# Will this change to a Trainium2 kernel pass its check?

The kernel runs 4 model parts in a row (falcon, t5enc, olmo, t5dec) on the 8 cores of one Trainium2 chip. It is written with Tile and Bass and kept as a source tree under src/, which a build step joins into one file. The check builds it, runs it in the instruction-level simulator with the race detector on, and compares the outputs with a reference. The source before the change passes.

## The change

~~~diff
--- a/src/common/plan.py
+++ b/src/common/plan.py
@@ -19,8 +19,9 @@
         (183, 192), (197, 201.875),
     ),
     "t5enc.down": ((0, 8), (16, 28)),
-    "t5enc.d": ((92, 120), (132, 139)),
-    "olmo.tail": ((92, 120), (132, 136)),
+    "t5enc.w2": ((116, 120),),
+    "t5enc.d": ((92, 116), (132, 139)),
+    "olmo.tail": ((92, 116), (132, 136)),
     "olmo.hidden": (
         (0, 8),
         (56, 84), (139, 183),
--- a/src/main.py
+++ b/src/main.py
@@ -26,11 +26,11 @@
     t5enc.feed_forward(b, early)
     tail = t5enc.Tail(b)
     olmo.queries_keys_values(c, b, tail)
-    olmo.attention(c)
+    d, mem0, steps = t5dec.make(program, c, b)
+    olmo.attention(c, mem0)
     olmo.output_projection(c, tail)
-    d, early = t5dec.make(program, c)
-    olmo.hidden(c, b, tail, early)
-    olmo.down_and_final(c, early, lambda order: t5dec.early_units(d, c, order), lambda: t5dec.start(d, c))
+    olmo.hidden(c, b, tail, steps)
+    olmo.down_and_final(c, steps, lambda order: t5dec.early_units(d, c, order), lambda: t5dec.start(d, c))
     t5dec.self_attention(d, c, lambda: olmo.last_rows(c))
     t5dec.cross(d)
     t5dec.feed_forward(d, tail)
--- a/src/olmo/kernel.py
+++ b/src/olmo/kernel.py
@@ -65,11 +65,12 @@
     tail("D3 T3", *lent(s, 7, 6))
 def lent(s, *banks):
     return [s.bank(n, [P, 512], name="tail") for n in banks]
-def attention(s):
-    qk_scales(s, 6)
+def attention(s, early):
+    arrived = qk_scales(s, 6)
     kh = [scale_keys(s, i, s.kr[i]) for i in range(NT)]
     qh = [scale_queries(s, i, s.qr[i]) for i in range(NT)]
     s.space.end_heap(*in_bytes(EARLY_HEAP)[0])
+    early.act(arrived)
     open_scores(s, 0, (2, 3))
     project(s, s.vps[1], "w_v", 1, range(0, 5))
     heads_T(s, kh[0], s.kT, 0, 0, "dve")
--- a/src/t5dec/kernel.py
+++ b/src/t5dec/kernel.py
@@ -16,9 +16,9 @@
     act_copy, broadcast_tokens, dve_scaled, gains, pick_x_columns, self_mix, self_probT, self_qk, self_scores,
     self_softmax, self_v, x_scales, x_squares, x_transposed,
 )
-def make(program, before):
+def make(program, before, first):
     st = State(program)
-    return st, early_steps(st, before)
+    return st, *early_steps(st, before, first)
 def early_units(st, before, order):
     if not st.lent:
         st.lent = True
--- a/src/t5dec/plan.py
+++ b/src/t5dec/plan.py
@@ -76,17 +76,17 @@
         loads.append(Load(flat(t[:]), rows, [t[:]]))
     return loads
 def first_loads(st):
-    return [*mem(st, 0), *square(st, "wck"), *row(st, "g_a", D), *square(st, "wq"), *square(st, "wk")]
+    return [*square(st, "wck"), *row(st, "g_a", D), *square(st, "wq"), *square(st, "wk")]
 def more_loads(st):
     loads = [*square(st, "wv"), *mem(st, 2), *row(st, "g_c", C), *row(st, "g_m", C), *mem(st, 3)]
     return [*loads, *by_core(st, "wo"), *square(st, "wcv"), *by_core(st, "wcq")]
-def early_steps(st, before):
-    def step(name, stage, loads):
+def early_steps(st, before, first):
+    def step(name, stage, loads, owner=before):
         def act(after):
-            take(st, before, stage)
+            take(st, owner, stage)
             st.stream.load(loads(st), after=after, fine=FINE)
         return Step(name, act)
-    return [
+    return step("mem0", "w2", lambda st: mem(st, 0), first), [
         step("first", "tail", first_loads), step("next", "hidden", lambda st: mem(st, 1)),
         load_step(st, "more", lambda: more_loads(st), fine=FINE),
     ]
--- a/src/t5enc/plan.py
+++ b/src/t5enc/plan.py
@@ -10,21 +10,25 @@
     w_o=56, w_g=64, kt=84, xres=87, **in_a_row(90, mixq0=512, mixq1=512, mixt0=512, mixt1=512),
     mix01=92, hid=92,
     **in_a_row(92, res2=512, res3=512, res4=512, res5=512),
-    block=100, block2=120, block3=132, scratch=139, w_u=163, bias=183, v=201.875,
+    block=100, block0=116, block2=120, block3=132, scratch=139, w_u=163, bias=183, v=201.875,
     **in_a_row(
         183, gu0=512, gu1=512, gu2=512, gl0=256, gl1=256, gl2=256, rb2_0=512, rb2_1=512,
         outp0=512, outp1=512, sst0=512, sst1=512, res0=512, res1=512,
     ),
 ))
-BLOCK, BLOCK2, BLOCK3, SCRATCH = 20 * 1024, 12 * 1024, 7 * 1024, 24 * 1024
+BLOCK, BLOCK0, BLOCK2, BLOCK3, SCRATCH = 16 * 1024, 4 * 1024, 12 * 1024, 7 * 1024, 24 * 1024
 IN_BLOCK = dict(
     mix=(slots(0, NT - 2, 4096), [8, 2 * P], BF16),
     xt=((0,), [KT_D // 2, T], BF16),
     pout=(slots(0, 2, 4096), [8, DC], BF16),
     half=((8192,), [4, DC], F32),
-    part=((12288, 16384), [8, DC], BF16),
+    part=((12288,), [8, DC], BF16),
     rb=((12288,), [T], F32),
-    xs=((16384,), [NT, DC], BF16),
+    spare=((15360,), [16], BF16),
+)
+IN_BLOCK0 = dict(
+    xs=((0,), [NT, DC], BF16),
+    part=((0,), [8, DC], BF16),
 )
 IN_BLOCK2 = dict(
     xt=((0,), [KT_D // 2, T], BF16),
@@ -51,10 +55,10 @@
 def landings(e):
     return in_blocks(e) + [t[:] for t in (e.mix01, *e.xy, *e.ssq)]
 def in_blocks(e):
-    return [e.xs[:, NT - 1, DC - 16 :], e.xt[1][:, 0, 0:16], e.xyraw[:, 0, 0:16]]
+    return [e.block("spare"), e.xs[:, NT - 1, DC - 16 :], e.xt[1][:, 0, 0:16], e.xyraw[:, 0, 0:16]]
 def part_view(e, i):
     if i in (0, NT - 1):
-        return e.block("part", 1 if i == 0 else 0)
+        return (e.block if i else e.block0)("part")
     return e.block2("part", i - 1) if i < 4 else e.block3("part")
 def mix_view(e, i):
     return e.block("mix", i - 2) if i > 1 else e.mix01[:, i, :].rearrange("p (r f) -> p r f", r=8)
--- a/src/t5enc/tiles.py
+++ b/src/t5enc/tiles.py
@@ -8,7 +8,7 @@
 from src.common.stream import Load, by_partition, by_tile
 from src.t5enc.config import D, D0, DC, DH, FC, HEADS, KT_D, NB, NF, NT, N_NEXT, N_XY, SSQ_GROUPS, STRIP, T
 from src.t5enc.plan import (
-    BLOCK, BLOCK2, BLOCK3, EARLY_HEAP, HEAP, IN_BLOCK, IN_BLOCK2, IN_BLOCK3, IN_SCRATCH, PLACES, SCRATCH,
+    BLOCK, BLOCK0, BLOCK2, BLOCK3, EARLY_HEAP, HEAP, IN_BLOCK, IN_BLOCK0, IN_BLOCK2, IN_BLOCK3, IN_SCRATCH, PLACES, SCRATCH,
 )
 class Encoder(Layer):
     def __init__(self, program):
@@ -30,10 +30,11 @@
     e.x = x
     e.mix01 = t("mix01", [P, 2, D])
     e.block = Region(t("block", [P, BLOCK // 2]), IN_BLOCK)
+    e.block0 = Region(t("block0", [P, BLOCK0 // 2]), IN_BLOCK0)
     e.block2 = Region(t("block2", [P, BLOCK2 // 2]), IN_BLOCK2)
     e.block3 = Region(t("block3", [P, BLOCK3 // 2]), IN_BLOCK3)
     e.scratch = Region(t("scratch", [P, SCRATCH // 2]), IN_SCRATCH)
-    e.rb, e.xs, e.xyraw = e.block("rb"), e.block("xs"), e.block3("xyraw")
+    e.rb, e.xs, e.xyraw = e.block("rb"), e.block0("xs"), e.block3("xyraw")
     e.xt = [e.block("xt"), e.block2("xt")]
     e.bias = e.several("bias", HEADS, [P, STRIP])
     e.w_o = t("w_o", [P, KT_D, DC])
~~~

## Review

The diff splits block at 116 KiB into block and block0 and moves xs and one part view into block0, with a new space w2 lent to the decoder for mem0. Which views and landings does src/t5enc/plan.py give for these tiles before the change?

~~~text
$ cat -n src/t5enc/plan.py | sed -n '1,80p'
1	from src.common.arena import in_a_row, places, slots
2	from src.common.base import BF16, F32, P, cut_in
3	from src.common.exchange import Block
4	from src.t5enc.config import DC, KT_D, NT, N_NEXT, N_PB, N_PT, N_SN, SSQ_GROUPS, T
5	EARLY_HEAP, HEAP = (31, 32), (194, 201.875)
6	PLACES = places(dict(
7	    w_k=0, w_q=8, w_v=16, qt=28,
8	    w_d0=0, w_d1=16,
9	    xy=32,
10	    w_o=56, w_g=64, kt=84, xres=87, **in_a_row(90, mixq0=512, mixq1=512, mixt0=512, mixt1=512),
11	    mix01=92, hid=92,
12	    **in_a_row(92, res2=512, res3=512, res4=512, res5=512),
13	    block=100, block2=120, block3=132, scratch=139, w_u=163, bias=183, v=201.875,
14	    **in_a_row(
15	        183, gu0=512, gu1=512, gu2=512, gl0=256, gl1=256, gl2=256, rb2_0=512, rb2_1=512,
16	        outp0=512, outp1=512, sst0=512, sst1=512, res0=512, res1=512,
17	    ),
18	))
19	BLOCK, BLOCK2, BLOCK3, SCRATCH = 20 * 1024, 12 * 1024, 7 * 1024, 24 * 1024
20	IN_BLOCK = dict(
21	    mix=(slots(0, NT - 2, 4096), [8, 2 * P], BF16),
22	    xt=((0,), [KT_D // 2, T], BF16),
23	    pout=(slots(0, 2, 4096), [8, DC], BF16),
24	    half=((8192,), [4, DC], F32),
25	    part=((12288, 16384), [8, DC], BF16),
26	    rb=((12288,), [T], F32),
27	    xs=((16384,), [NT, DC], BF16),
28	)
29	IN_BLOCK2 = dict(
30	    xt=((0,), [KT_D // 2, T], BF16),
31	    part=(slots(0, 3, 4096), [8, DC], BF16),
32	)
33	IN_BLOCK3 = dict(
34	    part=((0,), [8, DC], BF16),
35	    xyraw=((4096,), [2, T], BF16),
36	)
37	_PB = N_SN * T * 4
38	_PT = _PB + N_PB * T * 2
39	IN_SCRATCH = dict(
40	    sn=(slots(0, N_SN, T * 4), [T], F32),
41	    pb=(slots(_PB, N_PB, T * 2), [NT, P], BF16),
42	    pt=(slots(_PT, N_PT, T * 2), [NT, P], BF16),
43	    junk=((_PT,), [8 * DC], BF16),
44	)
45	START_BANKS = (5, 6, 7, 0, 1, 2, 3, 4)
46	PT_BANKS, O_BANK, FREE_BANK, SCORE_BANKS = (0, 1), 2, 3, (4, 6)
47	HAND_OVER_BANKS = (4, 5, 6, 7, 3)
48	KINDS = dict(mix=NT, xy=NT, part=3, out=2, ssq=len(SSQ_GROUPS))
49	SETS = Block([(kind, i) for kind, n in KINDS.items() for i in range(n)])
50	TAIL_SETS = [(kind, i) for kind in ("part", "out") for i in range(KINDS[kind], NT)]
51	def landings(e):
52	    return in_blocks(e) + [t[:] for t in (e.mix01, *e.xy, *e.ssq)]
53	def in_blocks(e):
54	    return [e.xs[:, NT - 1, DC - 16 :], e.xt[1][:, 0, 0:16], e.xyraw[:, 0, 0:16]]
55	def part_view(e, i):
56	    if i in (0, NT - 1):
57	        return e.block("part", 1 if i == 0 else 0)
58	    return e.block2("part", i - 1) if i < 4 else e.block3("part")
59	def mix_view(e, i):
60	    return e.block("mix", i - 2) if i > 1 else e.mix01[:, i, :].rearrange("p (r f) -> p r f", r=8)
61	def xy_view(e, i):
62	    return cut_in(e.xy[i][:], 8)
63	def out_view(e, i):
64	    return xy_view(e, i) if i < N_NEXT else part_view(e, i - 2)
65	def ssq_group(i):
66	    return next(n for n, group in enumerate(SSQ_GROUPS) if i in group)
67	def ssq_view(e, i):
68	    n = ssq_group(i)
69	    view = e.ssq[n][:].rearrange("p (r k c) -> p r k c", r=8, c=32)
70	    return view[:, :, SSQ_GROUPS[n].index(i), :]
71	START = """
72	    T0 U0 B1 T1 U1 B1 K0 T2 R0 K1 E R1 U2 E T3 K2 R2 E U3 T4 K3 R3 U4 E T5 K4 R4 K5 E U5
73	    R5 E Q0 V0
74	"""
75	ATTENTION = """
76	    L0 S0 Q2 S1 Q1 P0 V5 S2 V1 P1 V4 S3 V3 P2 S4 V2 L1 P3 S5 A0 Q3 A1 N0 P4 M0 A2 P5 S6 Q4 S7 A3 N1
77	    Q5 P6 M1 S8 A4 Y0 P7 Y3 A5 S9 N2 O0 P8 A6 X0 S10 H1 A7 M2 N3 P9 S11 O1
78	"""
79	HAND_OVER = """
80	    A8 M3 A9 N4 P10 P11 X1 M4 A10 A11 F0 N5 O2 O3 M5
~~~

Line 57 put part 0 at 116 KiB and line 64 makes out_view reuse part_view(i - 2), so block0 also receives an out message when N_NEXT is 2. Where are these views, xs, landings and in_blocks used, and what is N_NEXT?

~~~text
$ grep -rnE 'part_view|out_view|mix_view|xy_view|\.xs\b|in_blocks|landings\(|block0|e\.block\b|e\.block\(|N_NEXT|e\.rb\b|\.lend\(|take\(|hand_over\(|\.give\(' src
src/common/handover.py:32:def take(layer, before, stage):
src/common/handover.py:35:        layer.space.take(span)
src/common/handover.py:41:    take(layer, before, stage)
src/common/arena.py:7:    def take(self, who, lo, hi):
src/common/arena.py:37:    def take(self, *spans):
src/common/arena.py:39:            self.arena.bytes.take(self.who, lo, hi)
src/common/arena.py:70:        self.arena.banks.take(self.who, lo, hi)
src/common/constants.py:20:        space.take(*in_bytes(SHARED_KB))
src/t5dec/plan.py:86:            take(st, before, stage)
src/t5dec/kernel.py:45:    take(st, before, "down")
src/olmo/tiles.py:59:def landings(s, more):
src/olmo/kernel.py:21:    take(s, before, "o")
src/olmo/kernel.py:26:    s.ex.open(sets(tail.sets), landings(s, tail.landings))
src/olmo/kernel.py:116:    take(s, before, "down")
src/olmo/kernel.py:130:    take(s, before, "d")
src/falcon/plan.py:39:def attention_landings(k):
src/falcon/plan.py:46:def down_landings(k):
src/falcon/kernel.py:14:    k.space.take(*in_bytes(SPAN))
src/falcon/kernel.py:21:    k.ex.open(ATTENTION, attention_landings(k))
src/falcon/kernel.py:50:    k.ex.open(DOWN, down_landings(k))
src/t5enc/config.py:15:N_NEXT = 2
src/t5enc/project.py:40:    row = e.rb[:, i * P : (i + 1) * P]
src/t5enc/plan.py:4:from src.t5enc.config import DC, KT_D, NT, N_NEXT, N_PB, N_PT, N_SN, SSQ_GROUPS, T
src/t5enc/plan.py:51:def landings(e):
src/t5enc/plan.py:52:    return in_blocks(e) + [t[:] for t in (e.mix01, *e.xy, *e.ssq)]
src/t5enc/plan.py:53:def in_blocks(e):
src/t5enc/plan.py:54:    return [e.xs[:, NT - 1, DC - 16 :], e.xt[1][:, 0, 0:16], e.xyraw[:, 0, 0:16]]
src/t5enc/plan.py:55:def part_view(e, i):
src/t5enc/plan.py:57:        return e.block("part", 1 if i == 0 else 0)
src/t5enc/plan.py:59:def mix_view(e, i):
src/t5enc/plan.py:60:    return e.block("mix", i - 2) if i > 1 else e.mix01[:, i, :].rearrange("p (r f) -> p r f", r=8)
src/t5enc/plan.py:61:def xy_view(e, i):
src/t5enc/plan.py:63:def out_view(e, i):
src/t5enc/plan.py:64:    return xy_view(e, i) if i < N_NEXT else part_view(e, i - 2)
src/t5enc/attention.py:6:from src.t5enc.plan import mix_view
src/t5enc/attention.py:41:    e.ex.broadcast(("mix", i), mix_view(e, i), e.mixt[i % 2][:], **BY_RANK)
src/t5enc/ffn.py:7:from src.t5enc.config import DC, NF, NT, N_NEXT
src/t5enc/ffn.py:8:from src.t5enc.plan import out_view, part_view, ssq_group, xy_view
src/t5enc/ffn.py:22:    xy = xy_view(e, i).rearrange("p r (m t) -> p (r m) t", m=2)
src/t5enc/ffn.py:49:    nc, out, bank = e.nc, flat(e.block("pout", i)), e.next_bank()
(62 lines in all)
~~~

N_NEXT is 2 at src/t5enc/config.py:15, so out 2 uses part_view(0), now block0; the list also named ffn.py. When does src/t5enc/ffn.py send, land and read part and out 2?

~~~text
$ cat -n src/t5enc/ffn.py | sed -n '14,93p'
14	    gu, g = e.gu[n % 3], e.gl[n % 3]
15	    def activate():
16	        times_row(nc, cut_in(gu[:], 2), cut_in(bank[:, 0 : 2 * P], 2), e.rb2[i % 2][:])
17	        nc.scalar.activation(out=g[:], in_=gu[:, 0:P], func=ACTF.Gelu_apprx_tanh)
18	    def gate():
19	        nc.vector.tensor_tensor(hid_column(e, i, j), g[:], gu[:, P : 2 * P], ALU.mult)
20	    return activate, gate
21	def gate_and_up(e, bank, i, j):
22	    xy = xy_view(e, i).rearrange("p r (m t) -> p (r m) t", m=2)
23	    for half, w in ((0, e.w_g), (1, e.w_u)):
24	        last = product(e.nc, bank[:, half * P : (half + 1) * P], w[:, :, j * P : (j + 1) * P], xy)
25	    return last
26	def hid_column(e, i, j):
27	    return e.hid[i][:, j * P : (j + 1) * P]
28	def ffn_unit(e, i):
29	    nc, banks = e.nc, [e.next_bank() for _ in range(NF)]
30	    done = {
31	        ("sum", NF): [e.w_g, e.w_u, e.xy[i]],
32	        ("scale", NF): [*banks, e.rb2[i % 2]],
33	        ("gate", NF): [],
34	        ("product", NF): [*e.gu, *e.gl, e.hid[i]],
35	    }
36	    if i + 1 < NT:
37	        done["product", 3] = [e.ssq[ssq_group(i + 1)], e.sst[(i + 1) % 2]]
38	    gu, gl = lambda j: e.gu[j % 3], lambda j: e.gl[j % 3]
39	    with e.relay.section(done):
40	        gated_tiles(
41	            e.relay, nc, NF, 3,
42	            products=lambda j: gate_and_up(e, banks[j], i, j),
43	            scale=lambda j: times_row(nc, cut_in(gu(j)[:], 2), cut_in(banks[j][:, 0 : 2 * P], 2), e.rb2[i % 2][:]),
44	            activate=lambda j: nc.scalar.activation(out=gl(j)[:], in_=gu(j)[:, 0:P], func=ACTF.Gelu_apprx_tanh),
45	            multiply=lambda j: nc.vector.tensor_tensor(hid_column(e, i, j), gl(j)[:], gu(j)[:, P : 2 * P], ALU.mult),
46	            beside=lambda j: ffn_columns(e, i + 1) if j == 3 and i + 1 < NT else None,
47	        )
48	def down(e, i):
49	    nc, out, bank = e.nc, flat(e.block("pout", i)), e.next_bank()
50	    residual = [e.xyraw[:, m, i * P : (i + 1) * P] for m in range(2)]
51	    add_turned(nc, cut_in(bank[:, 0:DC], 2), residual, e.const.ident[:], True, True)
52	    e.res[i] = e.tile(f"res{i}", [P, DC])
53	    affine(nc, "act", e.res[i][:], bank[:, 0:DC])
54	    for n in range(4):
55	        bank, cols = e.next_bank(), slice(512 * n, 512 * n + 512)
56	        pairs = ((hid_column(e, i, k), e.w_d[k][:, cols]) for k in range(NF))
57	        e.last_matmul = accumulate(nc, bank[:], pairs)
58	        affine(nc, "dve" if n == 3 else "act", out[:, cols], bank[:])
59	def send_partials(e, i):
60	    e.ex.broadcast(("part", i), part_view(e, i), e.block("pout", i), rearrange="R p S f -> S p R f")
61	    e.ex.arrive(("part", i))
62	def combine(e, i):
63	    part, half = part_view(e, i), e.block("half")
64	    add = lambda out, a, b: e.nc.vector.tensor_tensor(out, a, b, ALU.add)
65	    e.arrived = add(half, part[:, 0:4, :], part[:, 4:8, :])
66	    add(half[:, 0:2, :], half[:, 0:2, :], half[:, 2:4, :])
67	    add(half[:, 0, :], half[:, 0, :], half[:, 1, :])
68	    add(own_rows(e, i), half[:, 0, :], e.res[i][:])
69	def own_rows(e, i):
70	    return e.outp[i % 2][:] if i < N_NEXT else out_view(e, i)[:, 0, :]
71	def send_out(e, i):
72	    if i < N_NEXT:
73	        e.ex.gather(("out", i), out_view(e, i), own_rows(e, i), **BY_RANK)
74	    else:
75	        rows_to_rank0(e.ex, ("out", i), own_rows(e, i), lambda r: out_view(e, i)[:, r, :])
76	def store_out(e, i):
77	    store_on_rank0(e, cut(e.out[i * P : (i + 1) * P, :], flat(out_view(e, i)), 1024))
~~~

The list named olmo/kernel.py lines 21, 26, 116 and 130, where spaces are taken and the exchange is opened, and the diff calls early.act(arrived) there. In which order do the tail reads, the opening, qk_scales and attention stand?

~~~text
$ cat -n src/olmo/kernel.py | sed -n '14,92p'
14	from src.olmo.plan import EARLY_HEAP, HEAPS, LATE_HEAP, sets
15	from src.olmo.tiles import (
16	    DEPTH, State, down_loads, early_steps, gate_up_loads, landings, load_pool_library, load_wo, make_late_constants,
17	    spread_angles, spread_gains, tiles,
18	)
19	def make(program, before):
20	    s = State(program)
21	    take(s, before, "o")
22	    return s, early_steps(s, before)
23	def queries_keys_values(s, before, tail):
24	    take_over(s, before, "g", (EARLY_HEAP, *HEAPS))
25	    tiles(s, before.rows)
26	    s.ex.open(sets(tail.sets), landings(s, tail.landings))
27	    load_pool_library(s)
28	    s.nc.scalar.preload_act_table_set("natural_log_exp_and_others")
29	    transpose_x(s, 0, (4, 5, 6, 7))
30	    q = [s.bank(0, [P, CW], F32, "q0")]
31	    s.keep_warm(2, 2)
32	    project(s, q[0], "w_q", 0, range(0, 8))
33	    spread_angles(s, 3)
34	    spread_gains(s, 1)
35	    gain_rows(s, 7)
36	    transpose_x(s, 1, (4, 5, 6, 7))
37	    v = s.vps = [s.bank(4 + i, [P, CW], F32, f"v{i}") for i in range(NT)]
38	    load_wo(s)
39	    s.stream.load(gate_up_loads(s, 2), depth=DEPTH)
40	    s.x.keep(s)
41	    project(s, q[0], "w_q", 0, range(8, KT))
42	    sum_squares(s, q[0], 0, 0)
43	    for i in range(NT):
44	        rope_tables(s, i, "q", s.gq)
45	        rope_tables(s, i, "k", s.gk)
46	    tail("C2 R2")
47	    rotate(s, q[0], "q", 0, s.qr[0])
48	    q.append(s.bank(2, [P, CW], F32, "q1"))
49	    project(s, q[1], "w_q", 1)
50	    sum_squares(s, q[1], 1, 0)
51	    rotate(s, q[1], "q", 1, s.qr[1])
52	    k = [s.bank(1, [P, CW], F32, "k0"), s.bank(3, [P, CW], F32, "k1")]
53	    project(s, k[0], "w_k", 0)
54	    sum_squares(s, k[0], 0, 1)
55	    rotate(s, k[0], "k", 0, s.kr[0])
56	    project(s, k[1], "w_k", 1)
57	    sum_squares(s, k[1], 1, 1)
58	    rotate(s, k[1], "k", 1, s.kr[1])
59	    s.stream.load(gate_up_loads(s, 3), depth=DEPTH)
60	    tail("W2")
61	    project(s, v[0], "w_v", 0, range(0, 4))
62	    send_statistics(s, 6, "ssq")
63	    project(s, v[0], "w_v", 0, range(4, KT))
64	    s.nc.scalar.copy(s.v[0][:], v[0][:])
65	    tail("D3 T3", *lent(s, 7, 6))
66	def lent(s, *banks):
67	    return [s.bank(n, [P, 512], name="tail") for n in banks]
68	def attention(s):
69	    qk_scales(s, 6)
70	    kh = [scale_keys(s, i, s.kr[i]) for i in range(NT)]
71	    qh = [scale_queries(s, i, s.qr[i]) for i in range(NT)]
72	    s.space.end_heap(*in_bytes(EARLY_HEAP)[0])
73	    open_scores(s, 0, (2, 3))
74	    project(s, s.vps[1], "w_v", 1, range(0, 5))
75	    heads_T(s, kh[0], s.kT, 0, 0, "dve")
76	    heads_T(s, qh[0], s.qT, 0, 1, "act")
77	    heads_T(s, kh[1], s.kT, 1, 4, "dve")
78	    heads_T(s, qh[1], s.qT, 1, 7, "act")
79	    scores(s, 0)
80	    open_scores(s, 1, (6, 0))
81	    scores(s, 1)
82	    row_max(s, 0, 0)
83	    row_max(s, 0, 1)
84	    exponents(s, 0, 0)
85	    exponents(s, 0, 1)
86	    row_max(s, 1, 0)
87	    project(s, s.vps[1], "w_v", 1, range(5, 11))
88	    s.keep_warm(1, 1)
89	    normalize(s, 0, 0)
90	    normalize(s, 0, 1)
91	    exponents(s, 1, 0)
92	    row_max(s, 1, 1)
~~~

Line 57, line 64 and ffn.py lines 69 to 77 show out 2 landing in block0 and a store reading it; tail runs C2 R2, W2, D3 T3 before attention, so mem0 may overlap that store, a send or the landing. What does the Tail class define for these letters?

~~~text
$ grep -rnE 'class Tail|store_out|send_out|combine\(|send_partials|rows_to_rank0|store_on_rank0|TAIL_SETS|\.rows\b|def qk_scales|def send_statistics|e\.arrived|own_rows|landings' src
src/common/handover.py:24:    def own_rows(self, layer, out, n):
src/common/routes.py:46:def store_on_rank0(layer, stores):
src/common/routes.py:48:def rows_to_rank0(ex, name, own, landing, *, far=None, group=None, quick=False, last=True):
src/common/plan.py:29:    "olmo.rows": ((8, 16), (24, 32), (36, 56), (84, 92), (136, 139), (183, TOP)),
src/common/exchange.py:33:    def open(self, block, landings):
src/common/exchange.py:35:        self._open, landings = ExitStack(), list(landings)
src/common/exchange.py:37:            self.tc.collective(replica_groups=WHOLE_CHIP, sems=block.slots, shared_outs=landings)
src/t5dec/kernel.py:6:from src.common.routes import gather_direct, rows_to_rank0, store_on_rank0
src/t5dec/kernel.py:47:    st.t["x"] = before.rows[0]
src/t5dec/kernel.py:59:    landings = [*st.arriving, *(st.t[f"memT{n}"] for n in range(OWN_TILES, RT)), st.t["outg"]]
src/t5dec/kernel.py:60:    st.ex.open(SETS, [*(t[:] for t in landings), before.out_all])
src/t5dec/kernel.py:134:        rows_to_rank0(st.ex, "out0", outg[:, 0, cols], lambda r, cols=cols: outg[:, r, cols], far="out1", last=h == 1)
src/t5dec/kernel.py:136:    store_on_rank0(st, [(st.out[:, 1024 * n : 1024 * n + 1024], die(n)) for n in range(2)])
src/olmo/final.py:6:from src.common.routes import rows_to_rank0, store_on_rank0
src/olmo/final.py:33:    s.rows = Rows([flat(s.mix_all[0][:])], 1, D)
src/olmo/final.py:34:    s.ex.gather("rows0", s.rows[0], s.rows0[:], group="rows", **SPREAD)
src/olmo/final.py:36:    store_on_rank0(s, [(s.out[0:P, :], s.rows[0])])
src/olmo/final.py:38:    rows_to_rank0(s.ex, "near", s.out_all[:, 0, :], lambda r: s.out_all[:, r, :], far="far")
src/olmo/final.py:43:    store_on_rank0(s, [store(*part) for part in ((0, 1), (1, 3), (4, 4))])
src/olmo/attention.py:43:def send_statistics(s, bank, name):
src/olmo/attention.py:50:def qk_scales(s, bank):
src/olmo/oproj.py:47:def own_rows(s, i):
src/olmo/tiles.py:59:def landings(s, more):
src/olmo/kernel.py:13:from src.olmo.oproj import o_project, own_rows, own_sums, x_part, y_norm, y_part
src/olmo/kernel.py:16:    DEPTH, State, down_loads, early_steps, gate_up_loads, landings, load_pool_library, load_wo, make_late_constants,
src/olmo/kernel.py:25:    tiles(s, before.rows)
src/olmo/kernel.py:26:    s.ex.open(sets(tail.sets), landings(s, tail.landings))
src/olmo/kernel.py:132:    s.x.own_rows(s, s.sbuf("xown", [P, NT, CW])[:], TOK)
src/olmo/kernel.py:174:    own_rows(s, 0)
src/olmo/kernel.py:180:    own_rows(s, 1)
src/falcon/mlp.py:6:from src.common.routes import ALL_ENGINES, NEAR_ENGINES, rows_to_rank0, store_on_rank0, swap
src/falcon/mlp.py:70:            nc.vector.tensor_tensor(k.own_rows[s][:, cut], acc[:, :width], rest[:, cut], ALU.add)
src/falcon/mlp.py:97:            k.ex.gather(name, k.landed[s][:], k.own_rows[s][:], group="rows", **BY_RANK)
src/falcon/mlp.py:100:            rows_to_rank0(k.ex, name, k.own_rows[s][:, cut], landing, group="rows", quick=width <= P)
src/falcon/mlp.py:106:    stores = lambda: store_on_rank0(k, [store(g) for g in range(2)])
src/falcon/plan.py:39:def attention_landings(k):
src/falcon/plan.py:46:def down_landings(k):
src/falcon/plan.py:48:    k.own_rows = [*k.several("own_rows", NS - 1, [P, DC], at="mix_src"), k.landed[NS - 1][:, 0, :]]
src/falcon/plan.py:49:    k.rows = Rows([flat(t[:]) for t in k.landed[: NS - 1]], 2, D)
src/falcon/kernel.py:9:from src.falcon.plan import ATTENTION, BANKS, DOWN, HEAP, PLACES, SPAN, attention_landings, down_landings
(67 lines in all)
~~~

The printed part held 40 of 67 lines and ended before src/t5enc/kernel.py, so the letters of Tail remain open. What text in src/common/handover.py defines take?

~~~text
$ grep -rnE . src/common/handover.py
1:from src.common.arena import BANKS, in_bytes
2:from src.common.base import BF16, P
3:from src.common.plan import PASSED
4:class Rows:
5:    def __init__(self, tiles, per, width):
6:        self.tiles, self.per, self.width = tiles, per, width
7:    def __len__(self):
8:        return len(self.tiles) * self.per
9:    def __getitem__(self, i):
10:        if i >= len(self):
11:            raise IndexError(i)
12:        n = i % self.per
13:        return self.tiles[i // self.per][:, n * self.width : (n + 1) * self.width]
14:    def own_columns(self, layer, out):
15:        sync, per = layer.nc.sync, self.per
16:        for n, tile_ in enumerate(self.tiles):
17:            mine = layer.mine(sync, out.shape[2])
18:            src = tile_.rearrange("p (g n) -> p g n", g=per)[:, :, mine]
19:            layer.stream.plain(out[:, per * n : per * n + per, :], src)
20:    def keep(self, layer):
21:        self.dram = layer.nc.dram_tensor(layer.name + "_x", [P * len(self), self.width], BF16)
22:        for i in range(len(self)):
23:            layer.stream.plain(self.dram[i * P : (i + 1) * P, :], self[i])
24:    def own_rows(self, layer, out, n):
25:        rows = self.dram.rearrange("(i r) d -> r i d", i=len(self))[layer.mine(layer.nc.sync, n), :, :]
26:        layer.stream.plain(out, rows.rearrange("t i (b c) -> (t b) i c", b=P // n))
27:class Step:
28:    def __init__(self, name, act, mbytes=0.0):
29:        self.name, self.act, self.mbytes = name, act, mbytes
30:def load_step(layer, name, loads, mbytes=0.0, **how):
31:    return Step(name, lambda after: layer.stream.load(loads(), after=after, name="early_" + name, **how), mbytes)
32:def take(layer, before, stage):
33:    for span in in_bytes(*PASSED[f"{before.name}.{stage}"]):
34:        before.space.drop(span)
35:        layer.space.take(span)
36:def take_banks(layer, before, *spans):
37:    for lo, hi in spans:
38:        before.space.drop_banks(lo, hi)
39:        layer.space.take_banks(lo, hi)
40:def take_over(layer, before, stage, heaps=(), banks=((0, BANKS),)):
(44 lines in all)
~~~

In src/common/handover.py, take at 32 to 35 drops a span of the owner and takes it for the new layer. What does Tail in src/t5enc/kernel.py, the module behind t5enc.Tail in the diff, do for C2, R2 and W2?

~~~text
$ cat -n src/t5enc/kernel.py | sed -n '1,80p'
1	from src.common.base import P
2	from src.common.constants import ones_where
3	from src.common.handover import take, take_over
4	from src.common.ordering import run_script
5	from src.common.psum import idle
6	from src.common.sections import Relay
7	from src.t5enc.attention import attend, mix, normalize, scores, softmax, transpose_p
8	from src.t5enc.config import KT_D, NF, NT
9	from src.t5enc.ffn import combine, down, ffn_unit, ffn_up, send_out, send_partials, store_out
10	from src.t5enc.plan import (
11	    ATTENTION, FEED_FORWARD, FREE_BANK, HAND_OVER, HAND_OVER_BANKS, O_BANK, PT_BANKS, SCORE_BANKS, SETS, START,
12	    START_BANKS, TAIL_SETS, in_blocks, landings,
13	)
14	from src.t5enc.project import first_k, project_qk, project_v, row_broadcast, row_stats, scale_qk, transpose_x
15	from src.t5enc.tiles import (
16	    Encoder, constants, early_steps, early_tiles, ffn_tiles, landing_tiles, load_down, load_rest, tiles,
17	)
18	from src.t5enc.wo import ffn_columns, ffn_row, ffn_row_on_pool, ffn_stats, project_o, residual_t, send_xy
19	def make(program, before):
20	    e = Encoder(program)
21	    take(e, before, "up")
22	    early_tiles(e)
23	    return e, early_steps(e)
24	def attention(e, before):
25	    take_over(e, before, "down")
26	    tiles(e, before.rows)
27	    e.relay = Relay(e.tc, "ffn", ("sum", "scale", "gate", "product"))
28	    banks = e.eight_banks()
29	    e.use_banks([banks[n] for n in START_BANKS])
30	    constants(e)
31	    e.x.own_columns(e, e.xs)
32	    load_rest(e)
33	    start(e)
34	    landing_tiles(e)
35	    for ssq in e.ssq:
36	        e.nc.gpsimd.memset(ssq[:], 0.0)
37	    ones_where(e.nc.gpsimd, e.flip[:], [[1, P]], 1 - P, 1)
38	    e.ex.open(SETS, landings(e))
39	    e.pt_bank = [e.bank(n, [P, 512], name="pt") for n in PT_BANKS]
40	    e.o_bank = e.bank(O_BANK, [P, 512], name="o")
41	    e.use_banks([e.bank(FREE_BANK, [P, 512], name="free")])
42	    e.s = [e.bank(n, [P, 1024], name="s") for n in SCORE_BANKS]
43	    run_script(ATTENTION, attention_steps(e))
44	def feed_forward(e, early):
45	    e.last_matmul = None
46	    ffn_tiles(e)
47	    banks = e.eight_banks()
48	    e.pt_bank, e.o_bank = [banks[n] for n in PT_BANKS], banks[O_BANK]
49	    steps = {**attention_steps(e), **feed_forward_steps(e), "Z": lambda n: early[n].act(e.last_matmul)}
50	    e.use_banks([banks[n] for n in HAND_OVER_BANKS])
51	    run_script(HAND_OVER, steps)
52	    e.use_banks(banks)
53	    run_script(FEED_FORWARD, steps)
54	    e.ex.close()
55	class Tail:
56	    sets = TAIL_SETS
57	    def __init__(self, e):
58	        self.e, self.steps, self.landings = e, feed_forward_steps(e), in_blocks(e)
59	    def __call__(self, script, *banks):
60	        self.e.use_banks(banks)
61	        run_script(script, self.steps)
62	def start(e):
63	    evacs, first = [], []
64	    def project_k(i):
65	        if i == 0:
66	            first.extend(e.next_bank() for _ in range(2))
67	            first_k(e, first, 0, KT_D // 2)
68	        elif i == 1:
69	            first_k(e, first, KT_D // 2, KT_D)
70	            evacs.extend(lambda n=n, bank=bank: scale_qk(e, 1, n, bank) for n, bank in enumerate(first))
71	        else:
72	            evacs.append(project_qk(e, 1, i))
73	    run_script(START, {
74	        "B": lambda n: idle(e.nc, e.next_bank()[:], e.const.ident, n),
75	        "T": lambda i: transpose_x(e, i),
76	        "U": lambda i: row_stats(e, i),
77	        "R": lambda i: row_broadcast(e, e.split[:, 2 * i : 2 * i + 2], e.rb[:, i * P : (i + 1) * P]),
78	        "K": project_k,
79	        "E": lambda: evacs.pop(0)(),
80	        "Q": lambda i: project_qk(e, 0, i)(),
~~~

Lines 55 to 61 of src/t5enc/kernel.py give Tail.landings as in_blocks(e), which holds xs, now block0; the bodies behind the letters C, R, W lie below line 80, so they remain open. What does open of src/common/exchange.py do with landings, and what do its sends and arrive wait on?

~~~text
$ cat -n src/common/exchange.py | sed -n '1,80p'
1	from contextlib import ExitStack
2	from concourse import bass
3	from src.common.base import CORES, ENG, WHOLE_CHIP
4	from src.common.ordering import note_own_send, skip_own_sends, skip_triggers
5	from src.common.routes import address, arms
6	BY_RANK = dict(repeat="R p f -> S p R f")
7	ROWS = dict(repeat="R p f -> S (R p) f")
8	SPREAD = dict(repeat="R (i j) f -> S (R i) (j f)", sizes={"i": 16, "j": 8})
9	class Block:
10	    def __init__(self, sets, groups=(), like=()):
11	        self.sets, self.groups, self.like = list(sets), list(groups), dict(like)
12	        assert len(set(self.sets)) == len(self.sets) and set(self.like) <= set(self.sets)
13	        self.slots = len(self.sets) - len(self.like) + len(self.groups)
14	class Set:
15	    def __init__(self, slot):
16	        self.slot, self.triggers = slot, []
17	        self.forget()
18	    def expect(self, count, into, ranks=range(CORES)):
19	        for rank in ranks:
20	            self.owed[rank] += count
21	            self.into[rank].append(into)
22	    def forget(self):
23	        self.owed, self.into = dict.fromkeys(range(CORES), 0), {r: [] for r in range(CORES)}
24	class Group:
25	    def __init__(self, slot):
26	        self.slot, self.due, self.sources = slot, dict.fromkeys(range(CORES), 0), {r: [] for r in range(CORES)}
27	    def note(self, rank, source, count):
28	        self.due[rank] += count
29	        self.sources[rank].append(source)
30	class Exchange:
31	    def __init__(self, tc):
32	        self.tc, self.nc, self.cc, self._open = tc, tc.nc, None, None
33	    def open(self, block, landings):
34	        assert self._open is None, "the block before is still open"
35	        self._open, landings = ExitStack(), list(landings)
36	        self.cc = self._open.enter_context(
37	            self.tc.collective(replica_groups=WHOLE_CHIP, sems=block.slots, shared_outs=landings)
38	        )
39	        free, self._sets = iter(self.cc.sems), {}
40	        for name in block.sets:
41	            shared = name in block.like
42	            self._sets[name] = Set(self._sets[block.like[name]].slot if shared else next(free))
43	        self._groups = {name: Group(next(free)) for name in block.groups}
44	    def close(self):
45	        for name in self._groups:
46	            self.settle(name)
47	        owing = [name for name, one in self._sets.items() if any(one.owed.values())]
48	        assert not owing, f"nobody awaits {owing}"
49	        self._open.close()
50	        self._open = None
51	    def broadcast(self, name, dst, src, *, group=None, **pattern):
52	        one, group = self._sets[name], group and self._groups[group]
53	        one.expect(self.cc.remote_dma_broadcast_einops(
54	            dst, src, remote_sem=one.slot, local_sem=group.slot if group else None, **pattern
55	        ), dst)
56	        one.triggers.append(self.cc.last_trigger.ins)
57	        note_own_send(self.tc, self.cc.last_trigger.ins)
58	        if group:
59	            for rank in range(CORES):
60	                group.note(rank, src, self.nc.gpsimd.remote_dma_broadcast_local_sem_inc)
61	    def arrive(self, name, into=None, hold=False):
62	        one = self._sets[name]
63	        owed, landed = set(one.owed.values()), one.into[0]
64	        assert len(owed) == 1, f"{name} brings the cores different counts: {one.owed}"
65	        one.forget()
66	        return self.cc.wait_inc(one.slot, *owed, acquire=landed if into is None else into, block_collective=hold)
67	    def arrive_on(self, rank, *names):
68	        for one in (self._sets[name] for name in names):
69	            self.cc.wait_inc(one.slot, one.owed[rank], acquire=one.into[rank])
70	    def forget(self, *names):
71	        for name in names:
72	            self._sets[name].forget()
73	    def gather(self, name, dst, src, **how):
74	        self.broadcast(name, dst, src, **how)
75	        return self.arrive(name)
76	    def skip_own(self, name, inst):
77	        skip_triggers(self.tc, inst.ins, self._sets[name].triggers)
78	    def send(self, name, moves, *, group=None, then=None, apart=False):
79	        group, plans = group and self._groups[group], {rank: moves(rank) for rank in range(CORES)}
80	        set_of = lambda rank: self._sets[name(rank) if callable(name) else name]
~~~

Lines 33 to 38 pass the landings to tc.collective as shared_outs and lines 51 to 57 give ungrouped sends no local semaphore, so a send from block0 may be freed late. What do the libraries say of shared_outs, and when is a source or landing of a collective free again?

~~~text
$ grep -rnE 'shared_outs|block_collective|local_sem: |end of the collective|collective.*(closes|exit|ends)|own_send' lib/concourse
(library or docs, not printed)
~~~

The grep pointed to lib/concourse/tile.py, lines 607 to 806 and 980; at 980 the destination tensor of a broadcast must be one of the declared landings by tensor name; the free time of a source was not shown. What do lines 596 to 670 promise about landings and sources?

~~~text
$ cat -n lib/concourse/tile.py | sed -n '592,670p'
(library or docs, not printed)
~~~

Lines 632 to 640 of tile.py say a send without local_sem keeps a completion that Tile tracks, while dependents on one with it inherit less. Which lines show the C, R and W bodies, the place of mem0, the closes, and where skip_own_sends drops a wait on a send?

~~~text
$ grep -rnE '"[CRW]": |\bmem[0-9]*=|def mem\b|"mem\{|"mem"|ex\.close\(|own_sends?\(|skip_triggers\(|arrive\("ssq|gather\(name|return .*(arrive|wait_inc)|def drop|release\(' src
src/common/arena.py:12:    def drop(self, who, lo, hi):
src/common/arena.py:40:    def drop(self, *spans):
src/common/arena.py:71:    def drop_banks(self, lo=0, hi=BANKS):
src/common/exchange.py:57:        note_own_send(self.tc, self.cc.last_trigger.ins)
src/common/exchange.py:66:        return self.cc.wait_inc(one.slot, *owed, acquire=landed if into is None else into, block_collective=hold)
src/common/exchange.py:75:        return self.arrive(name)
src/common/exchange.py:77:        skip_triggers(self.tc, inst.ins, self._sets[name].triggers)
src/common/exchange.py:98:                    skip_own_sends(self.tc, sent.ins, "it shares no bytes with the broadcasts before it")
src/common/exchange.py:108:            return self.cc.wait_inc(group.slot, count, acquire_for_writing=aps, block_collective=True)
src/common/ordering.py:8:def note_own_send(tc, trigger):
src/common/ordering.py:10:def skip_own_sends(tc, inst, reason="the wait for the arrival covers the core's own broadcast"):
src/common/ordering.py:12:def skip_triggers(tc, inst, triggers):
src/t5dec/config.py:29:        "mem": ("hbm", None),
src/t5dec/plan.py:14:    **{f"mem{n}": 163 + 4 * n for n in range(1, 4)},
src/t5dec/plan.py:31:    ["mix1", "u1", "q1", *(f"mem{n}" for n in range(4)), "mix20", "mix21", "u20", "u21", "q2",
src/t5dec/plan.py:33:    groups=["mix1", "mem", "gathered"],
src/t5dec/plan.py:48:        return accumulate(self.nc, out, pairs, each=lambda inst: skip_own_sends(self.tc, inst.ins), **how)
src/t5dec/plan.py:50:        return product(self.nc, out, w, x, ks, each=lambda inst: skip_own_sends(self.tc, inst.ins), **how)
src/t5dec/plan.py:61:def mem(st, n):
src/t5dec/plan.py:62:    t = st.sb(f"mem{n}", [P, D])
src/t5dec/plan.py:63:    return [Load(t[:], st.ins["mem"][P * n : P * n + P, :])]
src/t5dec/memory.py:13:    slots = st.t[f"mem{n}"][:].rearrange("r (d k) -> r k d", k=KD)
src/t5dec/memory.py:21:        swap(st.ex, f"mem{n}", 1, own, other, ALL_ENGINES, "mem", apart=True)
src/t5dec/kernel.py:88:    st.ex.settle("mem")
src/t5dec/kernel.py:137:    st.ex.close()
src/olmo/attention.py:49:    s.ex.gather(name, s.ssq_all[:], row[:], **ROWS)
src/olmo/kernel.py:190:    s.ex.close()
src/falcon/mlp.py:97:            k.ex.gather(name, k.landed[s][:], k.own_rows[s][:], group="rows", **BY_RANK)
src/falcon/kernel.py:48:    k.ex.close()
src/falcon/kernel.py:56:    k.ex.close()
src/t5enc/kernel.py:54:    e.ex.close()
src/t5enc/kernel.py:77:        "R": lambda i: row_broadcast(e, e.split[:, 2 * i : 2 * i + 2], e.rb[:, i * P : (i + 1) * P]),
src/t5enc/kernel.py:131:        "C": lambda i: combine(e, i),
src/t5enc/kernel.py:132:        "R": lambda i: send_out(e, i),
src/t5enc/kernel.py:133:        "W": lambda i: store_out(e, i),
~~~

Lines 131 to 133 of src/t5enc/kernel.py map C, R, W to combine, send_out, store_out, so W2 stores out 2; the 35 lines of that listing left mem0's own place unshown. How do store_on_rank0 and rows_to_rank0 at src/common/routes.py 46 and 48 order landing, send and store?

~~~text
$ cat -n src/common/routes.py | sed -n '36,96p'
36	    moves = lambda rank: [(engines, tile_[:, 0], [(to, tile_[:, i]) for i, to in die_peers(rank)])]
37	    ex.send(name, moves, group=group)
38	    ex.arrive(name, [tile_[:]])
39	def swap(ex, name, distance, src, dst, engines, group, apart=False):
40	    ex.send(name, lambda rank: [(engines, src, [(rank ^ distance, dst)])], group=group, apart=apart)
41	    ex.arrive(name, [dst])
42	def on_rank0(tc, act, engines=(ENG.SP,)):
43	    for _, rank in arms(tc, engines):
44	        if rank == 0:
45	            act()
46	def store_on_rank0(layer, stores):
47	    on_rank0(layer.tc, lambda: [layer.nc.sync.dma_start(out=out, in_=in_) for out, in_ in stores])
48	def rows_to_rank0(ex, name, own, landing, *, far=None, group=None, quick=False, last=True):
49	    sets = [name, far] if far else [name]
50	    moves = lambda rank: [(lanes_to_rank0(rank, quick), own, [(0, landing(rank))])] if rank else []
51	    then = lambda rank: ex.arrive_on(0, *sets) if last and rank == 0 else None
52	    ex.send(lambda rank: far if far and rank > 3 else name, moves, group=group, then=then)
53	    if last:
54	        ex.forget(*sets)
~~~

Lines 46 to 54 of routes.py show rank 0 acquiring the landing through arrive_on, and other ranks sending without a group. Still unread are mem0's own address, the return of qk_scales, the body of Exchange.send and bytes tracking in Tile.

## Verdict

1. The change lends 116 to 120 KiB as stage w2 and loads mem0 during olmo.attention. Block shrinks to 16 KiB from 100; block0 has 4 KiB at 116. The old part slot 1 and xs began at 100 + 16 = 116, so they keep their address.
2. Later users of block0: out_view (plan.py 63-64) with N_NEXT = 2 puts out 2 in part_view(0); TAIL_SETS starts parts at 3 and outs at 2, and outs 3 to 5 use part_view 1 to 3, in block2.
3. Landings: tile.py 980 requires the destination tensor of a broadcast to be declared; spare covers block and xs covers block0, in both exchanges. Spare at 15360 follows rb and stays inside 16384.
4. Weightiest risk: mem0 overwrites out 2 before it is sent or stored. C2 and R2 stand at olmo/kernel.py 46 and W2 at 60, before attention. On rank 0, arrive_on precedes the store (routes.py 51). Other ranks send without a group, so Tile likely tracks the source read (tile.py 632-637). The load must then wait for the store or send.
5. Deadlock: W2 and its arrival precede the load in program order, so no backward wait was seen.
6. Open: mem0 is [P, D], and its address, likely 116, was not printed; nor were the return of qk_scales and the body of Exchange.send. They are weighed as likely harmless.

Forecast: passes.

## The check

~~~text
tile_stack_falcon_t5_olmo_t5dec.py: 49 modules, 3487 lines
Relative error of output 0 in the simulator: 4.741e-03
Relative error of output 1 in the simulator: 6.382e-03
Relative error of output 2 in the simulator: 7.222e-03
Relative error of output 3 in the simulator: 8.185e-03
1 passed
~~~

## What the pass rests on

The check passed with four relative errors printed and none of the open points caused a failure. The order W2 before mem0's load is the likely base of safety; lines 12 and 40 of arena.py hold drop. What does dropping a span do with the tiles that lie in it, and with a tile placed over them?

~~~text
$ cat -n src/common/arena.py | sed -n '1,78p'
1	from src.common.base import BF16, F32, KB, row_bytes
2	from src.common.plan import SBUF_KB
3	BANK, BANKS = 2 * KB, 8
4	class Ledger:
5	    def __init__(self, what, size):
6	        self.what, self.size, self.spans = what, size, []
7	    def take(self, who, lo, hi):
8	        assert 0 <= lo < hi <= self.size, f"{who} takes {self.what} {lo}..{hi} of {self.size}"
9	        for a, b, other in self.spans:
10	            assert b <= lo or hi <= a, f"{who} takes {self.what} {lo}..{hi}, of which {other} holds {a}..{b}"
11	        self.spans.append((lo, hi, who))
12	    def drop(self, who, lo, hi):
13	        self.check(who, lo, hi)
14	        kept = []
15	        for a, b, other in self.spans:
16	            if b <= lo or hi <= a:
17	                kept.append((a, b, other))
18	                continue
19	            kept += [(x, y, other) for x, y in ((a, lo), (hi, b)) if x < y]
20	        self.spans = kept
21	    def check(self, who, lo, hi, name="a span"):
22	        at = lo
23	        for a, b, other in sorted(self.spans):
24	            if other == who and a <= at < b:
25	                at = b
26	        assert at >= hi, f"{who} asks for {name} on {self.what} {lo}..{hi} and does not hold {at}..{hi}"
27	class Arena:
28	    def __init__(self, sbuf, psum):
29	        self.sbuf, self.psum = sbuf, psum
30	        self.bytes, self.banks = Ledger("bytes", int(SBUF_KB * KB)), Ledger("banks", BANKS)
31	    def space(self, who, places=()):
32	        return Space(self, who, dict(places))
33	class Space:
34	    def __init__(self, arena, who, places):
35	        self.arena, self.who, self.places = arena, who, places
36	        self.heaps, self.found = [], {}
37	    def take(self, *spans):
38	        for lo, hi in spans:
39	            self.arena.bytes.take(self.who, lo, hi)
40	    def drop(self, *spans):
41	        for lo, hi in spans:
42	            self.arena.bytes.drop(self.who, lo, hi)
43	    def heap(self, *spans):
44	        self.heaps = [list(span) for span in spans]
45	    def more_heap(self, *spans):
46	        self.heaps += [list(span) for span in spans]
47	    def end_heap(self, lo, hi):
48	        self.heaps = [h for h in self.heaps if h[1] <= lo or h[0] >= hi]
49	    def _find(self, name, size):
50	        if name not in self.found:
51	            heap = next((h for h in self.heaps if h[1] - h[0] >= size), None)
52	            assert heap, f"{self.who}: no heap has {size} bytes for {name}, only {self.heaps}"
53	            self.found[name] = (heap[0], size)
54	            heap[0] += size
55	        at, room = self.found[name]
56	        assert size <= room, f"{self.who}: {name} grows from {room} to {size} bytes"
57	        return at
58	    def tile(self, name, shape, dtype=BF16, at=None, plus=0, bufs=1):
59	        size = -(-row_bytes(shape, dtype) // 32) * 32
60	        key = name if at is None else at
61	        offset = self.places[key] + plus if key in self.places else self._find(key, size * bufs)
62	        self.arena.bytes.check(self.who, offset, offset + size * bufs, name)
63	        return self.arena.sbuf.tile(list(shape), dtype, name=name, offset=offset, bufs=bufs)
64	    def several(self, name, n, shape, dtype=BF16, at=None):
65	        key, step = name if at is None else at, row_bytes(shape, dtype)
66	        if key not in self.places:
67	            return [self.tile(f"{name}{i}", shape, dtype) for i in range(n)]
68	        return [self.tile(f"{name}{i}", shape, dtype, key, i * step) for i in range(n)]
69	    def take_banks(self, lo=0, hi=BANKS):
70	        self.arena.banks.take(self.who, lo, hi)
71	    def drop_banks(self, lo=0, hi=BANKS):
72	        self.arena.banks.drop(self.who, lo, hi)
73	    def bank(self, index, shape, dtype=F32, name="bank"):
74	        size = row_bytes(shape, dtype)
75	        self.arena.banks.check(self.who, index, index + -(-size // BANK), name)
76	        return self.arena.psum.tile(list(shape), dtype, name=name, offset=BANK * index)
77	class Turns:
78	    def __init__(self, items):
~~~

Lines 12 to 20 and 58 to 63 of arena.py show drop changes a ledger alone and tile places the new tensor at a fixed offset in the SBUF pool. What does the library do when a placed tile overlaps an older one that is accessed again later in the trace?

~~~text
$ grep -rnE 'waiting for tile slot|overlapp?(s|ing|ed)? (tile|older|earlier|live)|after (it was |its )?release|use.after|offset: int|potentially conflicting|released (tile|at|when|after)' lib/concourse
(library or docs, not printed)
~~~

The documentation of Tile may state the rule in prose. Which lines of docs describe tiles placed by offset, their release, and an access to an older tile after a newer one has taken its bytes?

~~~text
$ grep -rnE 'offset=|waiting for tile slot|deadlock|releas(e|ed) .*tile|tile.*releas|overlap.*(tile|offset)' docs
(library or docs, not printed)
~~~

The greps pointed to docs/trainium-docs/programming-models/02-tile.md lines 48 to 65, where a tile's first write waits for tiles written earlier on its bytes; lib gave no rule. What do lines 44 to 68 state for an older tile used again after the newer one's first write?

~~~text
$ cat -n docs/trainium-docs/programming-models/02-tile.md | sed -n '44,68p'
(library or docs, not printed)
~~~

Line 48 of 02-tile.md says a first write on reused bytes waits for the last use of the older tile, so W2 traced after mem0's load makes the load wait for it. Do the stream loads of src/common/stream.py stand on the same engine and in fixed order, so that W2's SP store could stick behind?

~~~text
$ cat -n src/common/stream.py | sed -n '1,80p'
1	from src.common.base import BF16, P, row_bytes
2	from src.common.ordering import follow
3	RING = 16
4	BESIDE_EXCHANGE = 4
5	BUSY, FREE = 2048, 8192
6	class Load:
7	    def __init__(self, out, in_, tiles=None, desc=None):
8	        self.out, self.in_, self.tiles, self.desc = out, in_, tiles if tiles is not None else [out], desc
9	def cut(out, in_, width):
10	    n = out.shape[1]
11	    if len(out.shape) > 2:
12	        some = max(1, width // row_bytes((1, *out.shape[2:]), BF16))
13	        if some > 1 or len(out.shape) == 3 and row_bytes((1, *out.shape[2:]), BF16) == width:
14	            return [(out[:, lo : lo + some], in_[:, lo : lo + some]) for lo in range(0, n, some)]
15	        return [one for k in range(n) for one in cut(out[:, k], in_[:, k], width)]
16	    parts = next(k for k in range(1, n + 1) if n % k == 0 and 2 * n <= width * k)
17	    return [(out[:, lo : lo + n // parts], in_[:, lo : lo + n // parts]) for lo in range(0, n, n // parts)]
18	def by_partition(weight, lo=0, hi=None):
19	    return weight.rearrange("(p k) n -> p k n", p=P)[:, lo:hi, :]
20	def by_tile(weight):
21	    return weight.rearrange("(k p) n -> p k n", p=P)
22	class Stream:
23	    def __init__(self, tc):
24	        self.tc, self.nc = tc, tc.nc
25	        self.ring = [tc.alloc_semaphore(f"weights{n}") for n in range(RING)]
26	        self.issued = 0
27	    def load(self, loads, *, after=None, queue=None, depth=RING, name="stream", fine=None):
28	        queue = queue or self.nc.sync
29	        turns = [self.ring[(self.issued + n) % depth] for n in range(len(loads))]
30	        self.issued += len(loads)
31	        count, done = {}, {}
32	        whole = lambda one: fine is None or one.out.shape[0] < P
33	        pieces = [[(one.out, one.in_)] if whole(one) else cut(one.out, one.in_, fine) for one in loads]
34	        for sem, one, parts in zip(turns, loads, pieces):
35	            count[sem.name] = count.get(sem.name, 0) + 16 * len(parts)
36	            done[sem, count[sem.name]] = list(one.tiles)
37	        count.clear()
38	        with self.tc.tile_critical(done=done, name=name):
39	            section = self.tc.active_crit_inst
40	            for sem, one, parts in zip(turns, loads, pieces):
41	                if count.get(sem.name):
42	                    queue.wait_ge(sem, count[sem.name])
43	                extra = {} if one.desc is None else {"max_dma_last_dim": one.desc}
44	                for out, in_ in parts:
45	                    last = queue.dma_start(out=out, in_=in_, **extra).then_inc(sem, 16)
46	                count[sem.name] = count.get(sem.name, 0) + 16 * len(parts)
47	        if after is not None:
48	            follow(self.tc, section, after.ins, "leave the DMA engines to the exchange")
49	        return last
50	    def plain(self, out, in_, queue=None):
51	        return (queue or self.nc.sync).dma_start(out=out, in_=in_)
~~~

Lines 28 and 38 to 45 of stream.py show loads issued on nc.sync inside one critical section, and routes.py 46 to 47 put W2's store on the same nc.sync in a rank arm; whether the scheduler may exchange the two was not shown. Does the build stop if W2 is traced after mem0's load?

The trace order puts W2's store of the out 2 rows in block0, whose bytes mem0 takes, before mem0's load. Tile makes the first write on reused bytes wait for the last use of the older tile. With W2 traced after the load, the load section on SP waits for the end of block0, while the store stands in a later arm on the same SP. If that arm keeps its place behind the section, the two wait on each other at the build.

~~~diff
--- a/src/olmo/kernel.py
+++ b/src/olmo/kernel.py
@@ -57,7 +57,7 @@
     sum_squares(s, k[1], 1, 1)
     rotate(s, k[1], "k", 1, s.kr[1])
     s.stream.load(gate_up_loads(s, 3), depth=DEPTH)
-    tail("W2")
+    s.late_store = tail
     project(s, v[0], "w_v", 0, range(0, 4))
     send_statistics(s, 6, "ssq")
     project(s, v[0], "w_v", 0, range(4, KT))
@@ -71,6 +71,7 @@
     qh = [scale_queries(s, i, s.qr[i]) for i in range(NT)]
     s.space.end_heap(*in_bytes(EARLY_HEAP)[0])
     early.act(arrived)
+    s.late_store("W2")
     open_scores(s, 0, (2, 3))
     project(s, s.vps[1], "w_v", 1, range(0, 5))
     heads_T(s, kh[0], s.kT, 0, 0, "dve")
~~~

Likely a deadlock at the build: Tile's scheduler should report a wait for a tile slot, with the stream load of mem0 waiting for block0's release and the W2 arm on SP likely behind it.

~~~text
tile_stack_falcon_t5_olmo_t5dec.py: 49 modules, 3488 lines
E   concourse.bass_interp.DeadlockException: Deadlock detected!
E   Tile mem0_17651 (needed by I-27135, InstRemoteWaitInc from src/common/stream.py:38) is waiting for a slot of tag 'offset=118784 bytes=4096 bufs=1 align_bytes=32' of pool 'arena' (bufs=1); all of that tag's slots are held by block0_13843.
E   If the tiles on a line above must be live at the same time, raise bufs= for their tag or give some of them another tag.
E   If tiles on the same bytes must be live at the same time, give one of them other bytes, for example with offset= or a larger ring window.
Core 0 deadlocked waiting for tile slot mem0_17651 (space=SB, bytes=524288, tag=Some("offset=118784 bytes=4096 bufs=1 align_bytes=32_arena_95")) in I-27135
(cores stuck: [0]; every core's waits and its program are in check.log)
1 failed
~~~

## Why

In src/t5enc/plan.py, out 2 lands in part_view(0), which the change places in block0 at 116 KiB; src/olmo/kernel.py traces its store, tail("W2"), before mem0's load in attention. By 02-tile.md, the first write to a tile placed with offset= waits for the last use of older tiles already written there. The failed build shows mem0 and block0 on the same bytes: offset 118784, 4096 bytes. There W2 alone was moved behind early.act(arrived), and Tile's scheduler stopped with mem0 waiting for the slot that block0 held. The message does not show whether the W2 store on nc.sync stood behind the load section. The runs isolate neither spare nor other ranks' sends of out 2. In these runs, tracing out 2's store before the load that reuses its bytes held; tracing it after ended in a deadlock.

Read before the verdict: src/t5enc/plan.py:1-80, src/t5enc/ffn.py:14-93, src/olmo/kernel.py:14-92, src/t5enc/kernel.py:1-80, src/common/exchange.py:1-80, lib/concourse/tile.py:592-670, src/common/routes.py:36-96.
